# Will this change to a Trainium2 kernel pass its check?

The kernel runs 3 model parts in a row (unet, mamba780, pythia1b) on the 8 cores of one Trainium2 chip. It is written with Tile and Bass and kept as a source tree under src/, which a build step joins into one file. The check builds it, runs it in the instruction-level simulator with the race detector on, and compares the outputs with a reference. The source before the change passes.

## The change

~~~diff
--- a/src/schedule.py
+++ b/src/schedule.py
@@ -153,10 +153,8 @@
     k.sp.wait_ge(k.sem("mg.r24"), 64)
     stream.issue(k, pythia.L_PO, pythia.out(k) + pythia.down(k, 0) + pythia.down(k, 1))
     m_output.sum24(k, b[6])
-    rows.partial_send(k, 0)
     rows.partial_pe(k, 5, b[1], (k.sem("mg.t"), 3))
     rows.copy(k, 5, b[1])
-    rows.partial_send(k, 1)
     p_norm.mean(k, b[6][:, 312:336])
     rows.partial_pe(k, 6, b[2], (k.sem("mg.t"), 4))
     rows.copy(k, 6, b[2])
@@ -172,13 +170,15 @@
         p_qkv.project(k, i, out)
     rows.copy(k, 7, b[7])
     rows.copy(k, 8, b[5])
-    rows.partial_send(k, 2)
-    on_rank0_wait(k, "un.rows", GAIN, "y0.ok")
     k.pe.wait_ge(*rows.copied(k, 3))
     p_qkv.finish(k, b[4][:, 0:96], b[6][:, 0:48], b[0])
     k.pe.wait_ge(*rows.copied(k, 5))
     p_attention.scores(k, b[3], b[1])
     p_attention.softmax(k, b[1])
+    k.pool.wait_ge(*stream.loaded(k, pythia.L_DN1))
+    for j in range(3):
+        rows.partial_send(k, j)
+    on_rank0_wait(k, "un.rows", GAIN, "y0.ok")
     rows.squares_scale(k)
     ffn.up(k, b[0], range(0, 4))
     k.pe.wait_ge(k.sem("pq.dv"), 3)
@@ -187,15 +187,13 @@
     ffn.up(k, b[0], range(4, 8))
     load_table(k, GELU)
     ffn.gelu(k, b[0])
-    for j, bank in ((0, b[2]), (1, b[7])):
-        rows.finish(k, j, bank, rows.copied(k, 8))
-        rows.send(k, y1[j], j)
     p_output.partial(k, b[1])
     p_output.send(k, b[1])
 def last_rows(k, y1):
     b = k.ps
-    rows.finish(k, 2, b[5])
-    rows.send(k, y1[2], 2)
+    for j, bank in ((0, b[2]), (1, b[7]), (2, b[5])):
+        rows.finish(k, j, bank, rows.copied(k, 8))
+        rows.send(k, y1[j], j)
     rows.stored(k, 0)
     rows.stored(k, 1)
     p_output.rows(k, b[0])
~~~

## Review

The diff moves the calls of rows.partial_send, rows.finish and rows.send in src/schedule.py and adds a Pool wait on stream.loaded for L_DN1. What stands before and after each moved call in the code around the hunks?

~~~text
$ cat -n src/schedule.py | sed -n '130,209p'
130	    k.pe.wait_ge(k.sem("ms.dv"), 13)
131	    m_output.residual_rows(k, b[4], b[6])
132	    gate.gate(k, 1, b[5])
133	    rows.partial_pe(k, 0, b[7], (k.sem("mo.p24"), 1))
134	    rows.partial_pe(k, 1, b[5], (k.sem("mg.dv"), 2))
135	    p_prep.gains(k)
136	    rows.copy(k, 0, b[7])
137	    rows.copy(k, 1, b[5])
138	    m_output.residual_turn(k, b[0])
139	    gate.turn(k, 1, b[1])
140	    gate.gate(k, 0, b[3])
141	    rows.partial_pe(k, 2, b[4], (k.sem("mo.x"), 3))
142	    gate.turn(k, 0, b[2])
143	    rows.copy(k, 2, b[4])
144	    rows.squares_send(k)
145	    rows.partial_pe(k, 3, b[0], (k.sem("mo.x"), 4))
146	    rows.copy(k, 3, b[0])
147	    load_table(k, SQRT)
148	    rows.partial_pe(k, 4, b[3], (k.sem("mg.out"), 3))
149	    rows.copy(k, 4, b[3])
150	def pythia_layer(k, y1):
151	    b = k.ps
152	    k.sp.wait_ge(k.sem("mo.xp"), 1)
153	    k.sp.wait_ge(k.sem("mg.r24"), 64)
154	    stream.issue(k, pythia.L_PO, pythia.out(k) + pythia.down(k, 0) + pythia.down(k, 1))
155	    m_output.sum24(k, b[6])
156	    rows.partial_send(k, 0)
157	    rows.partial_pe(k, 5, b[1], (k.sem("mg.t"), 3))
158	    rows.copy(k, 5, b[1])
159	    rows.partial_send(k, 1)
160	    p_norm.mean(k, b[6][:, 312:336])
161	    rows.partial_pe(k, 6, b[2], (k.sem("mg.t"), 4))
162	    rows.copy(k, 6, b[2])
163	    p_norm.variance(k, b[6][:, 336:360])
164	    load_table(k, EXP)
165	    rows.partial_pe(k, 7, b[7], rows.copied(k, 0))
166	    rows.partial_pe(k, 8, b[5], rows.copied(k, 1))
167	    p_norm.affine(k, 0, "ha")
168	    p_norm.affine(k, 1, "hm")
169	    p_output.begin(k)
170	    k.pe.wait_ge(*rows.copied(k, 2))
171	    for i, out in enumerate((b[4][:, 0:48], b[4][:, 48:96], b[6][:, 0:48])):
172	        p_qkv.project(k, i, out)
173	    rows.copy(k, 7, b[7])
174	    rows.copy(k, 8, b[5])
175	    rows.partial_send(k, 2)
176	    on_rank0_wait(k, "un.rows", GAIN, "y0.ok")
177	    k.pe.wait_ge(*rows.copied(k, 3))
178	    p_qkv.finish(k, b[4][:, 0:96], b[6][:, 0:48], b[0])
179	    k.pe.wait_ge(*rows.copied(k, 5))
180	    p_attention.scores(k, b[3], b[1])
181	    p_attention.softmax(k, b[1])
182	    rows.squares_scale(k)
183	    ffn.up(k, b[0], range(0, 4))
184	    k.pe.wait_ge(k.sem("pq.dv"), 3)
185	    p_attention.turn(k, b[3], b[4])
186	    p_attention.mix(k, b[6])
187	    ffn.up(k, b[0], range(4, 8))
188	    load_table(k, GELU)
189	    ffn.gelu(k, b[0])
190	    for j, bank in ((0, b[2]), (1, b[7])):
191	        rows.finish(k, j, bank, rows.copied(k, 8))
192	        rows.send(k, y1[j], j)
193	    p_output.partial(k, b[1])
194	    p_output.send(k, b[1])
195	def last_rows(k, y1):
196	    b = k.ps
197	    rows.finish(k, 2, b[5])
198	    rows.send(k, y1[2], 2)
199	    rows.stored(k, 0)
200	    rows.stored(k, 1)
201	    p_output.rows(k, b[0])
202	    rows.stored(k, 2)
203	    k.pool.wait_ge(k.sem("po.own"), 64)
204	    on_rank0_wait(k, "po.y", GAIN, "y2.ok")
205	    for n in (3, 4):
206	        k.pool.wait_ge(*sent(k, n))
207	    k.pool.wait_ge(k.sem("mg.l"), 16 * 12)
208	    k.pool.wait_ge(k.sem("mr.l"), 16 * 3)
209	    sends_done(k, 5)
~~~

The read showed that partial_send for all three chunks now follows p_attention.softmax, and that finish and send for chunks 0 and 1 now follow p_output.partial and p_output.send. From the rows calls in src/schedule.py: which engine, tiles and semaphores does each of partial_send, finish, send and stored use in src/mamba/rows.py?

~~~text
$ cat -n src/mamba/rows.py | sed -n '1,80p'
1	from src.common.exchange import GAIN, deal, on_rank0_wait, to_rank0
2	from src.common.kernel import ALU, AXIS
3	from src.common.roots import by_pool
4	from src.mamba.config import CH, EPS, INNER, ROWS
5	BLOCKS = (2, 1, 0)
6	WHO = "ddadaaaaa"
7	def residual(k):
8	    s, p = k.sb, k.pool
9	    p.wait_ge(k.sem("un.y"), 4)
10	    deal(k, s["rx"][:, :, 0:1280], s["xt"][:, 0:3], "R (S a) i c -> S a i (R c)", k.sem("mr.x"), k.sem("mg.l"))
11	def repeat(k):
12	    k.pool.wait_ge(k.sem("mr.x"), 16)
13	    k.pool.tensor_copy(k.sb["rx"][:, :, 1280:CH], k.sb["rx"][:, :, 0:256]).then_inc(k.sem("mr.dup"), 1)
14	def spread(k, j, bank, *waits):
15	    s, i = k.sb, BLOCKS[j]
16	    for wait in ((k.sem("mr.dup"), 1), *waits):
17	        k.pe.wait_ge(*wait)
18	    for n in range(3):
19	        mm = k.pe.matmul(bank[32 * n : 32 * n + 32, :], s["eye_bf"][0:ROWS, 0:32], s["rx"][:, i, 512 * n : 512 * n + 512], tile_position=(0, 32 * n))
20	    mm.then_inc(k.sem("mr.sp"), 1)
21	    k.act.wait_ge(k.sem("mr.sp"), j + 1)
22	    k.act.copy(s["rxs"][:, i], bank[0:96, :]).then_inc(k.sem("mr.rx"), 1)
23	def squares_begin(k):
24	    k.pool.memset(k.sb["ssr"][:], 1.0)
25	def squares_send(k):
26	    k.pool.wait_ge(k.sem("mg.sq"), 3)
27	    for n in range(3):
28	        deal(k, k.sb["ssr"][32 * n : 32 * n + ROWS], k.sb["ssq"][:], "R (S a) i -> S a R i", k.sem("mr.s"), k.sem("mg.l"))
29	def squares_scale(k):
30	    v, dv, rs = k.dve, k.sem("mr.dv"), k.sb["rs"][:]
31	    v.wait_ge(k.sem("mr.s"), 48)
32	    v.tensor_reduce(rs, k.sb["ssr"][:].rearrange("p r i -> p i r"), AXIS.X, ALU.add).then_inc(dv, 1)
33	    v.wait_ge(dv, 1)
34	    v.tensor_scalar(rs, rs, 1.0 / INNER, EPS, ALU.mult, ALU.add).then_inc(dv, 1)
35	    k.pool.wait_ge(dv, 2)
36	    by_pool(k, rs).then_inc(k.sem("mr.pool"), 1)
37	def copied(k, x):
38	    return k.sem(f"mr.e{WHO[x]}"), WHO[: x + 1].count(WHO[x])
39	def partial_pe(k, x, bank, *waits):
40	    s, pe, i, n = k.sb, k.pe, BLOCKS[x // 3], x % 3
41	    for wait in ((k.sem("mg.t"), 2 + x // 3), *waits):
42	        pe.wait_ge(*wait)
43	    for m in range(3):
44	        mm = pe.matmul(bank[:], s["gT"][:, m, 128 * i : 128 * i + 128], s["wor"][:, m, 512 * n : 512 * n + 512], start=(m == 0), stop=(m == 2))
45	    mm.then_inc(k.sem("mr.pe"), 1)
46	def copy(k, x, bank):
47	    j, n = x // 3, x % 3
48	    eng = {"a": k.act, "d": k.dve}[WHO[x]]
49	    dst = (k.sb["pb"][:, j] if j < 2 else k.sb["pb2"][:])[:, 512 * n : 512 * n + 512]
50	    eng.wait_ge(k.sem("mr.pe"), x + 1)
51	    (eng.copy if WHO[x] == "a" else eng.tensor_copy)(dst, bank[:]).then_inc(copied(k, x)[0], 1)
52	def partial_send(k, j):
53	    k.pool.wait_ge(k.sem("mg.r24"), 64)
54	    for x in range(3 * j, 3 * j + 3):
55	        k.pool.wait_ge(*copied(k, x))
56	    src = k.sb["pb"][:, j] if j < 2 else k.sb["pb2"][:]
57	    deal(k, k.sb["rb"][:, BLOCKS[j]], src, "R (S a) c -> S (R a) c", k.sem(f"mr.r{j}"), k.sem("mr.l"))
58	def finish(k, j, bank, *waits):
59	    s, pe, v, i = k.sb, k.pe, k.dve, BLOCKS[j]
60	    for wait in ((k.sem(f"mr.r{j}"), 16), *waits):
61	        pe.wait_ge(*wait)
62	    for n in range(3):
63	        mm = pe.matmul(bank[32 * n : 32 * n + 32, :], s["pick"][:, 0:32], s["rb"][:, i, 512 * n : 512 * n + 512], tile_position=(0, 32 * n))
64	    mm.then_inc(k.sem("mr.fin"), 1)
65	    for wait in ((k.sem("mr.fin"), j + 1), (k.sem("mr.pool"), 1), (k.sem("mr.rx"), 3)):
66	        v.wait_ge(*wait)
67	    v.scalar_tensor_tensor(s["yb"][0:96, i], bank[0:96, :], s["rs"][:, i : i + 1], s["rxs"][:, i], ALU.mult, ALU.add).then_inc(k.sem("mr.y"), 1)
68	def send(k, dram, j):
69	    out = dram.rearrange("(s a) c -> s a c", s=8)
70	    def moves(r):
71	        return [(out[r, :, 512 * n : 512 * n + 512], k.sb["yb"][32 * n : 32 * n + ROWS, BLOCKS[j]]) for n in range(3)]
72	    k.pool.wait_ge(k.sem("mr.y"), j + 1)
73	    k.act.wait_ge(k.sem("mr.y"), j + 1)
74	    for dst, src in moves(0):
75	        k.act.dma_start(out=dst, in_=src).then_inc(k.sem(f"mo.own{j}"), 16)
76	    to_rank0(k, moves, f"mo.rows{j}")
77	def stored(k, j):
78	    k.pool.wait_ge(k.sem(f"mo.own{j}"), 48)
79	    on_rank0_wait(k, f"mo.rows{j}", GAIN, f"y1.{j}")
~~~

src/mamba/rows.py showed Pool deals pb and pb2 into rb, PE reads rb, and Pool sends yb. Open hazards: pb, pb2, rb, yb and rxs living longer, the Pool order, and banks b[2], b[7], b[5]. Following those tile names from rows.py: where are they placed or named in src/?

~~~text
$ grep -rnE '"(pb2?|rb|yb|rxs|rs|pick|xf|gelu|ge|po|wdn|dn1|ssr)"|L_DN1|L_PO\b' src
src/mamba/output.py:50:            mm = pe.matmul(bank[:, LAST * ch : LAST * ch + LAST], s["r24"][:, h, 128 * ch : 128 * ch + 128], s["pick"][0:96, 32 + 24 * h : 56 + 24 * h],
src/mamba/output.py:64:    v.tensor_tensor(s["xf"][:], y, s["rsb"][:].unsqueeze(1).to_broadcast([128, 12, LAST]), ALU.mult).then_inc(dv, 1)
src/mamba/output.py:67:    v.tensor_tensor(s["xT"][:, 0:12], s["xf"][:], s["xres"][:], ALU.add).then_inc(dv, 1)
src/mamba/rows.py:22:    k.act.copy(s["rxs"][:, i], bank[0:96, :]).then_inc(k.sem("mr.rx"), 1)
src/mamba/rows.py:24:    k.pool.memset(k.sb["ssr"][:], 1.0)
src/mamba/rows.py:28:        deal(k, k.sb["ssr"][32 * n : 32 * n + ROWS], k.sb["ssq"][:], "R (S a) i -> S a R i", k.sem("mr.s"), k.sem("mg.l"))
src/mamba/rows.py:30:    v, dv, rs = k.dve, k.sem("mr.dv"), k.sb["rs"][:]
src/mamba/rows.py:32:    v.tensor_reduce(rs, k.sb["ssr"][:].rearrange("p r i -> p i r"), AXIS.X, ALU.add).then_inc(dv, 1)
src/mamba/rows.py:49:    dst = (k.sb["pb"][:, j] if j < 2 else k.sb["pb2"][:])[:, 512 * n : 512 * n + 512]
src/mamba/rows.py:56:    src = k.sb["pb"][:, j] if j < 2 else k.sb["pb2"][:]
src/mamba/rows.py:57:    deal(k, k.sb["rb"][:, BLOCKS[j]], src, "R (S a) c -> S (R a) c", k.sem(f"mr.r{j}"), k.sem("mr.l"))
src/mamba/rows.py:63:        mm = pe.matmul(bank[32 * n : 32 * n + 32, :], s["pick"][:, 0:32], s["rb"][:, i, 512 * n : 512 * n + 512], tile_position=(0, 32 * n))
src/mamba/rows.py:67:    v.scalar_tensor_tensor(s["yb"][0:96, i], bank[0:96, :], s["rs"][:, i : i + 1], s["rxs"][:, i], ALU.mult, ALU.add).then_inc(k.sem("mr.y"), 1)
src/mamba/rows.py:71:        return [(out[r, :, 512 * n : 512 * n + 512], k.sb["yb"][32 * n : 32 * n + ROWS, BLOCKS[j]]) for n in range(3)]
src/mamba/plan.py:11:PLAN += pack("UG", 0, [("rx", (ROWS, 3, CH), BF), ("r24", (96, 2, CH), BF), ("link", (P, 384), BF), ("put2", (P, 2, 128), BF), ("pb", (P, 2, CH), BF),
src/mamba/plan.py:12:                       ("ssg24", (LAST, 8), F32), ("ssr", (96, 8, 3), F32)])
src/mamba/plan.py:13:PLAN += pack("UG", 9216, [("yb", (P, 3, 512), BF)])
src/mamba/plan.py:15:PLAN += pack("MA", 7680, [("rb", (P, 3, CH), BF)])
src/mamba/plan.py:19:PLAN += pack("UA", 19456, [("wcol", (P, 10), BF), ("pick", (P, 112), BF)])
src/mamba/plan.py:29:    ("rs", (96, 3), F32), ("rs24", (24, 1), F32), ("pickx", (P, 112), F32)])
src/mamba/plan.py:30:PLAN += pack("UG", 12288, [("pb2", (P, CH), BF)])
src/mamba/plan.py:31:PLAN += pack("MA", 16992, [("rxs", (96, 3, 512), BF)])
src/mamba/prep.py:47:    v.tensor_copy(s["pick"][:], s["pickx"][:]).then_inc(dv, 1)
src/pythia/norm.py:11:    x, xf = s["xT"][:, 0:OWN], s["xf"]
src/pythia/norm.py:30:    v.tensor_tensor(s["xh"][:], s["xf"][:], s["lnr"][:].unsqueeze(1).to_broadcast([128, OWN, TOK]), ALU.mult).then_inc(dv, 1)
src/pythia/output.py:5:from src.pythia.plan import L_DN0, L_DN1, L_PO
src/pythia/output.py:18:    for wait in ((k.sem("po.dv"), 2), (k.sem("pn.ac"), 1), loaded(k, L_PO), (k.sem("pa.dv"), 11)):
src/pythia/output.py:26:    for wait in (loaded(k, L_DN0), loaded(k, L_DN1), (k.sem("pf.ac"), 1)):
src/pythia/output.py:35:    v.tensor_copy(s["po"][:], bank[:]).then_inc(dv, 1)
src/pythia/output.py:38:        deal(k, s["rv"][:, g], s["po"][32 * g : 32 * g + TOK, :], "R (S a) c -> S (R a) c", k.sem("po.r"), k.sem("mg.l"))
src/pythia/output.py:43:    for lhs, rhs in ((s["pick"][0:TOK, 80:112], lambda g: s["rv"][:, g]), (s["ones_bf"][0:2, 0:32], lambda g: s["pbias"][:, 512 * g : 512 * g + 512])):
src/pythia/plan.py:15:    ("xf", (P, OWN, TOK), F32), ("xsq", (P, OWN, TOK), BF), ("xh", (P, OWN, TOK), BF), ("rsb", (P, TOK), F32), ("lnm", (P, TOK), F32), ("lnr", (P, TOK), F32),
src/pythia/plan.py:19:PLAN += pack("MA", 0, [("rv", (TOK, 4, 512), BF), ("po", (P, 512), BF), ("y2s", (P, 512), BF), ("smx", (TOK, 4), F32)])
src/pythia/plan.py:20:L_VP, L_UP0, L_UP1, L_PO, L_DN0, L_DN1 = range(MAMBA_LOADS, MAMBA_LOADS + 6)
src/schedule.py:154:    stream.issue(k, pythia.L_PO, pythia.out(k) + pythia.down(k, 0) + pythia.down(k, 1))
src/schedule.py:228:        k.sp.wait_ge(*stream.loaded(k, pythia.L_DN1))
~~~

The grep answered where the tiles sit: src/mamba/plan.py packs pb in UG, rb in MA at 7680, yb and pb2 in UG, and src/pythia/plan.py packs rv and po in MA from 0. Following those pack lines of src/mamba/plan.py: which tiles share the bytes of pb, pb2, rb, yb and rxs?

~~~text
$ cat -n src/mamba/plan.py | sed -n '1,36p'
1	from concourse import bass
2	from src.common.arena import pack
3	from src.common.kernel import BF, F32, P
4	from src.mamba.config import BC, CH, CHUNKS, EXTRA, HEADS, LAST, MINE, ROWS, U, WIDTH
5	from src.unet.plan import LOADS as UNET_LOADS
6	KC = CHUNKS + EXTRA
7	PLAN = pack("CONST", 4096, [("tri", (P, 128), F32), ("ones_f", (P, 128), F32), ("mask4", (P, 512), BF), ("mask_f", (P, 512), F32)])
8	PLAN += pack("MW", 0, [("wub", (P, KC, WIDTH), BF), ("wz", (P, KC, MINE), BF), ("wdt", (P, KC, HEADS), BF)])
9	PLAN += pack("CONST", 1632, [("tri_bf", (P, 128), BF), ("dah", (P, 18), BF), ("dal", (P, 18), BF), ("gT24", (P, 3, 32), BF)])
10	PLAN += pack("MO", 0, [("wor", (P, 3, CH), BF)])
11	PLAN += pack("UG", 0, [("rx", (ROWS, 3, CH), BF), ("r24", (96, 2, CH), BF), ("link", (P, 384), BF), ("put2", (P, 2, 128), BF), ("pb", (P, 2, CH), BF),
12	                       ("ssg24", (LAST, 8), F32), ("ssr", (96, 8, 3), F32)])
13	PLAN += pack("UG", 9216, [("yb", (P, 3, 512), BF)])
14	PLAN += pack("UG", 15360, [("p24", (96, 512), BF)])
15	PLAN += pack("MA", 7680, [("rb", (P, 3, CH), BF)])
16	PLAN += pack("UA", 6400, [
17	    ("E", (P, 18, 128), BF), ("vald", (P, 3, MINE), BF), ("vald2", (P, 2, MINE), BF), ("S1", (P, MINE), BF), ("S2", (P, MINE), BF),
18	    ("ysum", (P, 2, MINE), F32)])
19	PLAN += pack("UA", 19456, [("wcol", (P, 10), BF), ("pick", (P, 112), BF)])
20	PLAN += pack("UA", 2560, [("xrow", (LAST, CH), BF), ("xres", (P, 12, LAST), BF)])
21	PLAN += pack("MA", 0, [("sq", (P, CHUNKS, 384), BF)])
22	PLAN += pack("MA", 0, [("sz", (P, 3, MINE), BF), ("mg", (P, 3, MINE), BF), ("gT", (P, 3, 384), BF), ("sqj", (P, MINE), BF)])
23	PLAN += pack("MA", 7680, [("Rb", (P, 384), F32), ("uS", (P, 5, 392), BF), ("valT", (P, 3, 384), BF), ("putT", (P, 384), BF), ("getT", (P, 384), BF)])
24	PLAN += pack("MA", 16992, [
25	    ("dg", (P, 20, 128), BF), ("dskip", (P, 3, 128), BF), ("mvrow", (17, 128), BF), ("trow", (4, 640), BF), ("brow3", (1, 18), BF),
26	    ("gcol", (P, 17), F32), ("tapc", (P, 20), F32), ("b18", (P, 18), F32), ("skc", (P, 3), F32), ("rst", (P, 3), F32),
27	    ("dx", (P, 18), F32), ("dl", (P, 18), F32), ("dt", (P, 18), F32), ("da", (P, 18), F32), ("na", (P, 6), F32), ("nrl", (P, 18), F32),
28	    ("tot", (P, 18), F32), ("er", (P, 18), F32), ("de", (P, 18), F32), ("et", (P, 18), F32), ("ssq", (P, 3), F32),
29	    ("rs", (96, 3), F32), ("rs24", (24, 1), F32), ("pickx", (P, 112), F32)])
30	PLAN += pack("UG", 12288, [("pb2", (P, CH), BF)])
31	PLAN += pack("MA", 16992, [("rxs", (96, 3, 512), BF)])
32	FIRST = UNET_LOADS
33	L_U, L_UX, L_BC, L_BCX, L_KP, L_Z, L_ZX, L_O = range(FIRST, FIRST + 8)
34	LOADS = FIRST + 8
35	def _rows(dst, src):
36	    by = src.rearrange("(r q) n -> r q n", q=160)
~~~

The src grep named src/pythia/plan.py line 19 as the pack of rv and po in MA, and line 20 as the load numbers. Which Pythia tiles are packed over the UG and MA bytes of pb, pb2, rb and yb, and at which offsets?

~~~text
$ cat -n src/pythia/plan.py | sed -n '1,50p'
1	from src.common.arena import pack
2	from src.common.kernel import BF, F32, P
3	from src.mamba.plan import L_KP, LOADS as MAMBA_LOADS
4	from src.pythia.config import CHUNKS, HEAD, NROWS, OWN, TOK, UP
5	PLAN = pack("PK", 0, [("kT", (P, 2, TOK, 128), BF), ("pwq", (P, CHUNKS, HEAD), BF), ("pwk", (P, CHUNKS, HEAD), BF), ("pwv", (P, CHUNKS, HEAD), BF),
6	                      ("vp", (P, TOK, HEAD), BF)])
7	PLAN += pack("MA", 0, [("kp", (P, TOK, HEAD), BF)])
8	PLAN += pack("UW", 0, [("wup", (P, CHUNKS, 128 * UP), BF)])
9	PLAN += pack("UW", 0, [("pbias", (2, 2048), BF)])
10	PLAN += [("wdown", (P, UP, 2048), BF, "MW", 0), ("pwo", (P, 2, 2048), BF, "MW", 32768)]
11	PLAN += pack("SPARE", 3584, [("prow", (NROWS, 128), BF), ("pcol", (P, NROWS), F32), ("rot", (64, 64), BF)])
12	PLAN += pack("UA", 1280, [("y2row", (TOK, 2048), BF)])
13	PLAN += pack("UA", 6400, [
14	    ("xT", (P, CHUNKS, TOK), BF), ("ha", (P, CHUNKS, TOK), BF), ("hm", (P, CHUNKS, TOK), BF), ("pgain", (P, 4, CHUNKS, TOK), BF), ("pt1", (P, CHUNKS, TOK), BF),
15	    ("xf", (P, OWN, TOK), F32), ("xsq", (P, OWN, TOK), BF), ("xh", (P, OWN, TOK), BF), ("rsb", (P, TOK), F32), ("lnm", (P, TOK), F32), ("lnr", (P, TOK), F32),
16	    ("dgs", (TOK, TOK), F32), ("qk", (P, 2, 2, TOK), BF), ("vT", (P, 2, TOK), F32), ("prod", (P, 2, TOK), F32), ("sS", (P, TOK), F32),
17	    ("pe1", (TOK, 130), BF), ("pT", (P, TOK), BF), ("dg2", (TOK, 2, TOK), F32), ("rp", (P, 2, TOK), F32), ("mixT", (P, 2, 32), BF),
18	    ("upb", (P, UP, TOK), F32), ("hid", (P, UP, TOK), BF), ("eye8", (P, 128), BF)])
19	PLAN += pack("MA", 0, [("rv", (TOK, 4, 512), BF), ("po", (P, 512), BF), ("y2s", (P, 512), BF), ("smx", (TOK, 4), F32)])
20	L_VP, L_UP0, L_UP1, L_PO, L_DN0, L_DN1 = range(MAMBA_LOADS, MAMBA_LOADS + 6)
21	def _thirds(dst, src, cuts):
22	    return [(dst[:, a:b], src[:, a:b]) for a, b in zip(cuts, cuts[1:])]
23	def _rows(x):
24	    return x.rearrange("(k p) n -> p k n", p=128)
25	def early(k):
26	    past = k.ins["pythia1b_k_past"].rearrange("b o s e -> s (b o) e")
27	    return [_thirds(k.sb["kp"], past, (0, 8, 16, 24))]
28	def attention(k, x, a, b):
29	    return [(k.sb[f"pw{x}"][:, a:b], _rows(k.ins[f"pythia1b_w_{x}"])[:, a:b])]
30	def values(k):
31	    return [_thirds(k.sb["vp"], k.ins["pythia1b_v_past"].rearrange("b o s e -> s (b o) e"), (0, 8, 16, 24))]
32	def up(k, half):
33	    cuts = (0, 3, 6, 8) if half == 0 else (8, 11, 14, 16)
34	    return [_thirds(k.sb["wup"], _rows(k.ins["pythia1b_w_up"]), cuts)]
35	def down(k, half):
36	    cuts = (0, 2, 3, 4) if half == 0 else (4, 6, 7, 8)
37	    return [_thirds(k.sb["wdown"], _rows(k.ins["pythia1b_w_down"]), cuts)]
38	def out(k):
39	    o, w = _rows(k.ins["pythia1b_w_o"]), k.sb["pwo"]
40	    return [[(w[:, 0], o[:, 0]), (w[:, 1, 0:1024], o[:, 1, 0:1024]), (w[:, 1, 1024:2048], o[:, 1, 1024:2048])]]
~~~

The plans place rv, po, y2s in MA from 0, the same start as sz, mg, gT, and kp; pb2 and yb share UG bytes with r24. If rv is filled from other cores, the mr.r waits before that send may have guarded mg and gT. From line 38 of src/pythia/output.py: what do partial and send wait for now?

~~~text
$ cat -n src/pythia/output.py | sed -n '1,65p'
1	from src.common.exchange import deal, to_rank0
2	from src.common.kernel import ALU
3	from src.common.stream import issue_by, loaded
4	from src.pythia.config import TOK, UP
5	from src.pythia.plan import L_DN0, L_DN1, L_PO
6	GROUPS = range(4)
7	def begin(k):
8	    k.dve.tensor_scalar(k.sb["eye8"][:], k.sb["eye"][:], 0.125, None, ALU.mult).then_inc(k.sem("po.dv"), 1)
9	    k.dve.memset(k.sb["mixT"][:, :, TOK:32], 0.0).then_inc(k.sem("po.dv"), 1)
10	def biases(k):
11	    k.sp.wait_ge(k.sem("pf.pe"), 1)
12	    issue_by(k.sp, k.sem("w.b"), [(k.sb["pbias"][i : i + 1, :], k.ins[f"pythia1b_{x}"].unsqueeze(0)) for i, x in enumerate(("b_o", "b_down"))])
13	def partial(k, bank):
14	    s, pe = k.sb, k.pe
15	    def add(g, lhs, rhs, a, b, start=False, stop=False):
16	        n = lhs.shape[1]
17	        return pe.matmul(bank[32 * g : 32 * g + n, a:b], lhs, rhs, start=start, stop=stop, skip_group_check=True, tile_position=(0, 32 * g))
18	    for wait in ((k.sem("po.dv"), 2), (k.sem("pn.ac"), 1), loaded(k, L_PO), (k.sem("pa.dv"), 11)):
19	        pe.wait_ge(*wait)
20	    for m in range(2):
21	        for g in GROUPS:
22	            add(g, s["mixT"][:, m], s["pwo"][:, m, 512 * g : 512 * g + 512], 0, 512, start=(m == 0))
23	    for i in range(4):
24	        for g in GROUPS:
25	            add(g, s["xT"][:, 4 * g + i], s["eye8"][:], 128 * i, 128 * i + 128)
26	    for wait in (loaded(k, L_DN0), loaded(k, L_DN1), (k.sem("pf.ac"), 1)):
27	        pe.wait_ge(*wait)
28	    for j in range(UP):
29	        for g in GROUPS:
30	            mm = add(g, s["hid"][:, j], s["wdown"][:, j, 512 * g : 512 * g + 512], 0, 512, stop=(j == UP - 1))
31	    mm.then_inc(k.sem("po.pe"), 1)
32	def send(k, bank):
33	    s, v, p, dv = k.sb, k.dve, k.pool, k.sem("po.dv")
34	    v.wait_ge(k.sem("po.pe"), 1)
35	    v.tensor_copy(s["po"][:], bank[:]).then_inc(dv, 1)
36	    p.wait_ge(dv, 3)
37	    for g in GROUPS:
38	        deal(k, s["rv"][:, g], s["po"][32 * g : 32 * g + TOK, :], "R (S a) c -> S (R a) c", k.sem("po.r"), k.sem("mg.l"))
39	def rows(k, bank):
40	    s, pe, v, n = k.sb, k.pe, k.dve, TOK // 8
41	    pe.wait_ge(k.sem("po.r"), 64)
42	    pe.wait_ge(k.sem("w.b"), 32)
43	    for lhs, rhs in ((s["pick"][0:TOK, 80:112], lambda g: s["rv"][:, g]), (s["ones_bf"][0:2, 0:32], lambda g: s["pbias"][:, 512 * g : 512 * g + 512])):
44	        for g in GROUPS:
45	            mm = pe.matmul(bank[32 * g : 32 * g + 32, :], lhs, rhs(g), start=(lhs.shape[0] == TOK), stop=(lhs.shape[0] == 2), skip_group_check=True,
46	                           tile_position=(0, 32 * g))
47	    mm.then_inc(k.sem("po.pe"), 1)
48	    v.wait_ge(k.sem("po.pe"), 2)
49	    v.tensor_copy(s["y2s"][:], bank[:]).then_inc(k.sem("po.dv"), 1)
50	    def moves(r):
51	        return [(s["y2row"][n * r : n * r + n, 512 * g : 512 * g + 512], s["y2s"][32 * g : 32 * g + n, :]) for g in GROUPS]
52	    for eng in (k.pool, k.act):
53	        eng.wait_ge(k.sem("po.dv"), 4)
54	    issue_by(k.act, k.sem("po.own"), moves(0))
55	    to_rank0(k, moves, "po.y")
~~~

The plans left open which tiles at MA from 0 are still read when a peer writes rv. Following the names sz, mg, gT and sqj of line 22 of src/mamba/plan.py, and the counts mg.sq and mg.t: where is each accessed, and on which engine?

~~~text
$ grep -rnE '"(sz|mg|gT|sqj|kp|sq)"|mg\.(sq|t|out|dv|r24)"|MINE =|MINE,|mr\.s"|^(TOK|CH|MINE|HEADS|ROWS)\b|"(MA|UG)":|\("(MA|UG)"' src
src/mamba/proj.py:2:from src.mamba.config import BC, MINE, U
src/mamba/norm.py:8:    y, sq = k.sb["yT"], k.sb["sq"]
src/mamba/norm.py:22:            mm = pe.matmul(bank[:, i : i + 1], s["sq"][:, ch, 128 * i : 128 * i + 128], s["wcol"][:, ch : ch + 1], start=(ch == 0), stop=(ch == 9))
src/mamba/config.py:2:HEADS, HEAD = 6, 64
src/mamba/config.py:3:MINE = HEADS * HEAD
src/mamba/config.py:5:ROWS = 16
src/mamba/output.py:30:    pe.wait_ge(k.sem("mg.t"), 1)
src/mamba/output.py:38:    here, sent = k.sem("mg.r24"), k.sem("mg.l")
src/mamba/output.py:39:    p.wait_ge(k.sem("mg.sq"), 1)
src/mamba/output.py:47:    pe.wait_ge(k.sem("mg.r24"), 64)
src/mamba/output.py:53:    v.wait_ge(k.sem("mg.r24"), 64)
src/mamba/rows.py:26:    k.pool.wait_ge(k.sem("mg.sq"), 3)
src/mamba/rows.py:28:        deal(k, k.sb["ssr"][32 * n : 32 * n + ROWS], k.sb["ssq"][:], "R (S a) i -> S a R i", k.sem("mr.s"), k.sem("mg.l"))
src/mamba/rows.py:31:    v.wait_ge(k.sem("mr.s"), 48)
src/mamba/rows.py:41:    for wait in ((k.sem("mg.t"), 2 + x // 3), *waits):
src/mamba/rows.py:44:        mm = pe.matmul(bank[:], s["gT"][:, m, 128 * i : 128 * i + 128], s["wor"][:, m, 512 * n : 512 * n + 512], start=(m == 0), stop=(m == 2))
src/mamba/rows.py:53:    k.pool.wait_ge(k.sem("mg.r24"), 64)
src/mamba/gate.py:7:    k.act.activation(k.sb["sz"][:, c], bank[:, 0:MINE], ACT.Identity, scale=k.sb["rst"][:, c : c + 1]).then_inc(k.sem("mg.z"), 1)
src/mamba/gate.py:10:    k.act.activation(k.sb["sz"][:, c], k.sb["sz"][:, c], ACT.Silu).then_inc(k.sem("mg.ac"), 1)
src/mamba/gate.py:18:        v.tensor_tensor(s["ysum"][:, c - 1], y, s["ysum"][:, c - 1], ALU.add).then_inc(k.sem("mg.dv"), 1)
src/mamba/gate.py:19:        v.wait_ge(k.sem("mg.dv"), 3 - c)
src/mamba/gate.py:21:    v.tensor_tensor(s["mg"][:, c], y, s["sz"][:, c], ALU.mult).then_inc(k.sem("mg.out"), 1)
src/mamba/gate.py:22:    a.wait_ge(k.sem("mg.out"), 3 - c)
src/mamba/gate.py:24:        a.wait_ge(k.sem("mg.sq"), 2 - c)
src/mamba/gate.py:25:    a.activation(s["sqj"][:], s["mg"][:, c], ACT.Square, accum_out=s["ssq"][:, c : c + 1]).then_inc(k.sem("mg.sq"), 1)
src/mamba/gate.py:29:    pe.wait_ge(k.sem("mg.out"), n)
src/mamba/gate.py:30:    turn_blocks(k, zip(columns(b, 3), columns(s["mg"][:, c], 3))).then_inc(k.sem("mg.pe"), 1)
src/mamba/gate.py:35:        v.tensor_tensor(s["gT24"][:, :, 0:24], src[:, :, 104:128], gain.to_broadcast([128, 3, 24]), ALU.mult).then_inc(k.sem("mg.t"), 1)
src/mamba/gate.py:36:    v.tensor_tensor(s["gT"][:, :, 128 * c : 128 * c + 128], src, gain.to_broadcast([128, 3, 128]), ALU.mult).then_inc(k.sem("mg.t"), 1)
src/mamba/plan.py:4:from src.mamba.config import BC, CH, CHUNKS, EXTRA, HEADS, LAST, MINE, ROWS, U, WIDTH
src/mamba/plan.py:11:PLAN += pack("UG", 0, [("rx", (ROWS, 3, CH), BF), ("r24", (96, 2, CH), BF), ("link", (P, 384), BF), ("put2", (P, 2, 128), BF), ("pb", (P, 2, CH), BF),
src/mamba/plan.py:13:PLAN += pack("UG", 9216, [("yb", (P, 3, 512), BF)])
src/mamba/plan.py:14:PLAN += pack("UG", 15360, [("p24", (96, 512), BF)])
src/mamba/plan.py:15:PLAN += pack("MA", 7680, [("rb", (P, 3, CH), BF)])
src/mamba/plan.py:21:PLAN += pack("MA", 0, [("sq", (P, CHUNKS, 384), BF)])
src/mamba/plan.py:22:PLAN += pack("MA", 0, [("sz", (P, 3, MINE), BF), ("mg", (P, 3, MINE), BF), ("gT", (P, 3, 384), BF), ("sqj", (P, MINE), BF)])
src/mamba/plan.py:23:PLAN += pack("MA", 7680, [("Rb", (P, 384), F32), ("uS", (P, 5, 392), BF), ("valT", (P, 3, 384), BF), ("putT", (P, 384), BF), ("getT", (P, 384), BF)])
src/mamba/plan.py:24:PLAN += pack("MA", 16992, [
src/mamba/plan.py:30:PLAN += pack("UG", 12288, [("pb2", (P, CH), BF)])
src/mamba/plan.py:31:PLAN += pack("MA", 16992, [("rxs", (96, 3, 512), BF)])
(56 lines in all)
~~~

The imports of src/mamba/rows.py take deal, to_rank0 and on_rank0_wait from src/common/exchange.py, and the diff calls stream.loaded. Does deal write into peers' SBUF, and what flow control stands in it?

~~~text
$ grep -rnE . src/common/exchange.py
1:from concourse.bass import Dst, RemoteDMATransfer
2:from concourse.replica_groups import get_cc_xor_peer_info
3:from src.common.kernel import CORES
4:PIECES = 64
5:def to_all(k, dst, src, pattern, arrived, local, **sizes):
6:    return k.pool.remote_dma_broadcast_einops(dst, src, remote_sem=arrived, local_sem=local, repeat=pattern, sizes=sizes or None)
7:def deal(k, dst, src, pattern, arrived, local):
8:    return k.pool.remote_dma_broadcast_einops(dst, src, remote_sem=arrived, local_sem=local, rearrange=pattern)
9:def arrival(k, n, piece):
10:    return k.sem(f"ag{n % 2}{piece}")
11:def sent(k, n):
12:    return k.sem(f"agl{n % 2}"), PIECES * (n // 2 + 1)
13:def gather160(k, n, buf, wide, fold, cut, sem, value):
14:    width = wide.shape[1]
15:    js = width // 128
16:    local = k.sem(f"agl{n % 2}")
17:    def straight(piece, a, b):
18:        to_all(k, buf[:, 0:8, a:b], wide[:, a:b], "R p t -> S p R t", arrival(k, n, piece), local)
19:    k.pool.wait_ge(sem, value - 1)
20:    straight("A", 0, cut)
21:    k.pool.wait_ge(sem, value)
22:    for h in range(2):
23:        to_all(k, buf[:, 8 + h, 0:width], fold[h : 32 * js : 2, :], "R (j c) t -> S (R c) (j t)", arrival(k, n, "F"), local, j=js)
24:    straight("B", cut, width)
25:def engines(rank):
26:    mask = get_cc_xor_peer_info(rank, rank).peer_dma_mask
27:    return [e for e in range(16) if mask >> e & 1]
28:GAIN = sum(len(engines(r)) for r in range(1, CORES))
29:def to_rank0(k, moves, sem):
30:    for arm in k.pool.switch_core_id(n=128):
31:        r = arm.logical % CORES
32:        if r == 0:
33:            k.pool.nop()
34:            continue
35:        peer = get_cc_xor_peer_info(arm.logical, r)
36:        assert peer.peer_dma_mask == sum(1 << e for e in engines(r))
37:        pieces = [([src], [Dst(dst, rid=peer.peer_routing_id, pnc=peer.peer_pid, write_sem=k.sem(sem))]) for dst, src in moves(r)]
38:        k.pool.remote_dma_fused([RemoteDMATransfer(dma_engine_mask=peer.peer_dma_mask, pieces=pieces)], local_sem=k.sem("p2p"))
39:def on_rank0_wait(k, sem, value, ready):
40:    for arm in k.pool.switch_core_id(n=128):
(52 lines in all)
~~~

The greps placed rv over mg in MA: p_output.send waits on po.dv 3 before its deals, and no flow control showed in the lines printed from exchange.py. Following deal and to_all there: which other transfers between cores exist, so which arrivals tell a sender how far a peer's PE has come?

~~~text
$ grep -rnE '\b(deal|to_all|to_rank0|gather160|remote_dma\w*|all_core\w*|barrier)\(|on_rank0_wait\(' src
src/mamba/output.py:40:    to_all(k, s["ssg24"][:].unsqueeze(2), s["ssq"][128 - LAST : 128, 2:3], "R p i -> S p R i", here, sent)
src/mamba/output.py:43:        to_all(k, s["r24"][:, :, 512 * n : 512 * n + 512], s["p24"][32 * n : 32 * n + LAST, :], "R (h a) c -> S (R a) h c", here, sent, h=2)
src/mamba/rows.py:10:    deal(k, s["rx"][:, :, 0:1280], s["xt"][:, 0:3], "R (S a) i c -> S a i (R c)", k.sem("mr.x"), k.sem("mg.l"))
src/mamba/rows.py:28:        deal(k, k.sb["ssr"][32 * n : 32 * n + ROWS], k.sb["ssq"][:], "R (S a) i -> S a R i", k.sem("mr.s"), k.sem("mg.l"))
src/mamba/rows.py:57:    deal(k, k.sb["rb"][:, BLOCKS[j]], src, "R (S a) c -> S (R a) c", k.sem(f"mr.r{j}"), k.sem("mr.l"))
src/mamba/rows.py:76:    to_rank0(k, moves, f"mo.rows{j}")
src/mamba/rows.py:79:    on_rank0_wait(k, f"mo.rows{j}", GAIN, f"y1.{j}")
src/pythia/output.py:38:        deal(k, s["rv"][:, g], s["po"][32 * g : 32 * g + TOK, :], "R (S a) c -> S (R a) c", k.sem("po.r"), k.sem("mg.l"))
src/pythia/output.py:55:    to_rank0(k, moves, "po.y")
src/schedule.py:176:    on_rank0_wait(k, "un.rows", GAIN, "y0.ok")
src/schedule.py:204:    on_rank0_wait(k, "po.y", GAIN, "y2.ok")
src/common/exchange.py:5:def to_all(k, dst, src, pattern, arrived, local, **sizes):
src/common/exchange.py:6:    return k.pool.remote_dma_broadcast_einops(dst, src, remote_sem=arrived, local_sem=local, repeat=pattern, sizes=sizes or None)
src/common/exchange.py:7:def deal(k, dst, src, pattern, arrived, local):
src/common/exchange.py:8:    return k.pool.remote_dma_broadcast_einops(dst, src, remote_sem=arrived, local_sem=local, rearrange=pattern)
src/common/exchange.py:13:def gather160(k, n, buf, wide, fold, cut, sem, value):
src/common/exchange.py:18:        to_all(k, buf[:, 0:8, a:b], wide[:, a:b], "R p t -> S p R t", arrival(k, n, piece), local)
src/common/exchange.py:23:        to_all(k, buf[:, 8 + h, 0:width], fold[h : 32 * js : 2, :], "R (j c) t -> S (R c) (j t)", arrival(k, n, "F"), local, j=js)
src/common/exchange.py:29:def to_rank0(k, moves, sem):
src/common/exchange.py:38:        k.pool.remote_dma_fused([RemoteDMATransfer(dma_engine_mask=peer.peer_dma_mask, pieces=pieces)], local_sem=k.sem("p2p"))
src/common/exchange.py:39:def on_rank0_wait(k, sem, value, ready):
src/unet/output.py:15:    gather160(k, 4, s["yT"], s["x0"][:, 0:384], s["x1"], CUT, y, 2)
src/unet/output.py:31:    to_rank0(k, lambda r: [(rows_view(dram)[:, :, MINE * r : MINE * r + MINE], k.sb["xt"][:])], "un.rows")
src/unet/conv.py:42:    gather160(k, n, k.sb[buf], k.sb["h0"][:], k.sb["h1"], CUT, k.sem("un.h"), 2 * n + 2)
src/unet/load.py:14:    k.pool.remote_dma_hostgen_rebase()
~~~

The earlier grep named src/mamba/gate.py lines 22 to 30 as readers of mg. With mr.s fired by mg.sq 3, the order of PE's turn of chunk 0 against that count decides the rv hazard. What do gate and turn wait for and increment?

~~~text
$ cat -n src/mamba/gate.py | sed -n '1,40p'
1	from src.common.kernel import ACT, ALU, BF
2	from src.common.turn import columns, turn as turn_blocks
3	from src.mamba.config import MINE
4	def copy_z(k, c, bank):
5	    k.act.wait_ge(k.sem("mj.pe"), 11 - c)
6	    k.act.wait_ge(k.sem("mn.pool"), 1)
7	    k.act.activation(k.sb["sz"][:, c], bank[:, 0:MINE], ACT.Identity, scale=k.sb["rst"][:, c : c + 1]).then_inc(k.sem("mg.z"), 1)
8	def silu(k, c):
9	    k.act.wait_ge(k.sem("mg.z"), 3 - c)
10	    k.act.activation(k.sb["sz"][:, c], k.sb["sz"][:, c], ACT.Silu).then_inc(k.sem("mg.ac"), 1)
11	def gate(k, c, bank):
12	    s, v, a = k.sb, k.dve, k.act
13	    v.wait_ge(k.sem("ms.pe"), 10 - 2 * c)
14	    v.wait_ge(k.sem("mg.ac"), 3 - c)
15	    y = bank[:, 0:MINE]
16	    if c:
17	        v.wait_ge(k.sem("ms.dv"), 14 - c)
18	        v.tensor_tensor(s["ysum"][:, c - 1], y, s["ysum"][:, c - 1], ALU.add).then_inc(k.sem("mg.dv"), 1)
19	        v.wait_ge(k.sem("mg.dv"), 3 - c)
20	        y = s["ysum"][:, c - 1]
21	    v.tensor_tensor(s["mg"][:, c], y, s["sz"][:, c], ALU.mult).then_inc(k.sem("mg.out"), 1)
22	    a.wait_ge(k.sem("mg.out"), 3 - c)
23	    if c < 2:
24	        a.wait_ge(k.sem("mg.sq"), 2 - c)
25	    a.activation(s["sqj"][:], s["mg"][:, c], ACT.Square, accum_out=s["ssq"][:, c : c + 1]).then_inc(k.sem("mg.sq"), 1)
26	def turn(k, c, bank):
27	    s, pe, v, n = k.sb, k.pe, k.dve, 3 - c
28	    b = bank[:].bitcast(BF)
29	    pe.wait_ge(k.sem("mg.out"), n)
30	    turn_blocks(k, zip(columns(b, 3), columns(s["mg"][:, c], 3))).then_inc(k.sem("mg.pe"), 1)
31	    v.wait_ge(k.sem("mg.pe"), n)
32	    src = b[:, 0:384].rearrange("p (m t) -> p m t", m=3)
33	    gain = s["gcol"][:, 14:17].unsqueeze(2)
34	    if c == 2:
35	        v.tensor_tensor(s["gT24"][:, :, 0:24], src[:, :, 104:128], gain.to_broadcast([128, 3, 24]), ALU.mult).then_inc(k.sem("mg.t"), 1)
36	    v.tensor_tensor(s["gT"][:, :, 128 * c : 128 * c + 128], src, gain.to_broadcast([128, 3, 128]), ALU.mult).then_inc(k.sem("mg.t"), 1)
~~~

The diff puts a Pool wait on stream.loaded for L_DN1 in front of partial_send, and src/pythia/output.py imports loaded from src/common/stream.py. Can a load's semaphore be reused so the count is ambiguous, and can the loads depend on anything Pool does later?

~~~text
$ cat -n src/common/stream.py | sed -n '1,60p'
1	RING = 8
2	TURN = 48
3	def ring(k, i):
4	    return k.sem(f"w{i % RING}")
5	def loaded(k, i):
6	    return ring(k, i), TURN * (i // RING + 1)
7	def issue(k, first, loads):
8	    for i, parts in enumerate(loads, first):
9	        assert len(parts) == 3
10	        if i >= RING:
11	            k.sp.wait_ge(ring(k, i), TURN * (i // RING))
12	        for dst, src in parts:
13	            k.sp.dma_start(out=dst, in_=src).then_inc(ring(k, i), 16)
14	def issue_by(eng, sem, parts):
15	    for dst, src in parts:
16	        eng.dma_start(out=dst, in_=src).then_inc(sem, 16)
~~~

The Pool queue order is a second hazard: turn and mix may lean on Pool, now behind the L_DN1 wait. From the calls p_attention.softmax, turn and mix in src/schedule.py: which Pool waits and Pool instructions stand in the Pythia files?

~~~text
$ grep -rnE 'k\.pool|by_pool|pool\b|sem\("pa\.|\bp\.(wait_ge|tensor|dma|mem)' src/pythia
src/pythia/output.py:18:    for wait in ((k.sem("po.dv"), 2), (k.sem("pn.ac"), 1), loaded(k, L_PO), (k.sem("pa.dv"), 11)):
src/pythia/output.py:33:    s, v, p, dv = k.sb, k.dve, k.pool, k.sem("po.dv")
src/pythia/output.py:36:    p.wait_ge(dv, 3)
src/pythia/output.py:52:    for eng in (k.pool, k.act):
src/pythia/attention.py:6:    s, pe, v, ap, dv, qk = k.sb, k.pe, k.dve, k.sem("pa.pe"), k.sem("pa.dv"), k.sb["qk"]
src/pythia/attention.py:23:    s, v, a, ap, dv, mx = k.sb, k.dve, k.act, k.sem("pa.pe"), k.sem("pa.dv"), k.sb["smx"]
src/pythia/attention.py:27:    a.activation(s["pe1"][:, 0 : PAST + 1], bank[0:TOK, 0 : PAST + 1], ACT.Exp, bias=mx[:, 0:1], accum_out=mx[:, 1:2]).then_inc(k.sem("pa.ac"), 1)
src/pythia/attention.py:28:    v.wait_ge(k.sem("pa.ac"), 1)
src/pythia/attention.py:35:    s, pe, v, ap, dv = k.sb, k.pe, k.dve, k.sem("pa.pe"), k.sem("pa.dv")
src/pythia/attention.py:36:    pe.wait_ge(k.sem("pa.ac"), 1)
src/pythia/attention.py:48:    s, pe, v, ap, dv = k.sb, k.pe, k.dve, k.sem("pa.pe"), k.sem("pa.dv")
~~~

The stream lines showed loaded as a ring count, and src/pythia lines showed no Pool step in attention; the gate lines showed squares and turn of mg wait separately on mg.out. Between mr.s and po.r the transfer grep gave the mr.r arrivals of src/mamba/rows.py:57, which follow a peer's PE partials, but p_output.partial and p_output.send do not wait for them. Does the check report the unguarded rv write over mg?

## Verdict

1. The change puts p_output.partial and p_output.send before every rows.finish, and moves partial_send after softmax.
2. src/pythia/output.py:38 deals po into rv of all cores. rv (src/pythia/plan.py:19) takes MA bytes 0 to 4096 (4*512*2). src/mamba/plan.py:22 puts mg at 2304 (3*384*2) to 4608, so mg[0] at 2304 to 3072 is overwritten.
3. Peer PE reads mg[0] in gate.turn (gate.py:29-30), after mg.out 3.
4. Before, PE waited mr.r0 and mr.r1 in finish ahead of po.pe. Those arrivals follow the peers' copies of x 0 to 5; partial 4 stands after turn 0 on PE. This guarded mg.
5. Now partial waits for local counts (output.py:18, 26), and send for po.dv 3. Of peers, the sender knows mg.r24 and mr.s. mr.s follows mg.sq 3 (rows.py:26), an ACT square that is not ordered with PE's turn 0. The deal is therefore unordered with that read. This weighs most.
6. gT starts at 4608, beyond rv; local po over gT follows PE's partials in order.
7. Pool order: L_DN1 is issued by SP after mo.xp and mg.r24; the attention lines have no Pool step, so no cycle is seen. The ring count of L_DN1, the last of the loads in the plan, is likely unambiguous.
8. yb and pb2 share UG with r24, but their writes come no earlier. Banks b[2], b[7], b[5] are held longer; ffn and gelu use b[0]. Likely safe, though the ffn file was not opened.

Forecast: data race.

## The check

~~~text
tile_stack_unet_mamba780_pythia1b.py: 39 modules, 1889 lines
E   concourse.bass_interp.WorkerRaceCondition: Worker process crashed during simulation: 1 (exit code 1), 2 (exit code 1), 3 (exit code 1), 4 (exit code 1), 5 (exit code 1), 6 (exit code 1), 7 (exit code 1), 8 (exit code 1)
E   Worker 1 raised bass_rust.RaceCondition: Multi-core race on timed_kernel/rv_251: prior op issued by core 0, current op issued by core 6 (detected on core 0)
E   WRITE(timed_kernel/rv_251) without proper synchronization with prior op READ(timed_kernel/mg_179) which is core 0 PE instruction #1154, but this WRITE is only synchronized with core 0 PE instructions through #1149.
E   Prior Instruction I-2563 :  PE Matmult out=[dt.bfloat16@bank2_set+128:[[1024, 128], [1, 128]]] in=[dt.bfloat16@timed_kernel/eye_bf_97_set:[[128, 128], [1, 128]], dt.bfloat16@timed_kernel/mg_179_set+128:[[1152, 128], [1, 128]]] start_tensor_calc=True stop_tensor_calc=True is_transpose=True tile_size=(128, 128) tile_position=(0, 0)  layer=timed_kernel
E   Current Instruction I-3478 :  PL RemoteDMABroadcastHostgenTriggerAnt out=[dt.bfloat16@timed_kernel/rv_251_set+1024:[[2048, 24], [1, 512]]] in=[dt.bfloat16@timed_kernel/po_252_set+32768:[[512, 24], [1, 512]]] contiguous_bytes=1024 remote_sem=228 remote_sem_name=po_r local_sem_update=SyncUpdate(sync_type='semaphore', id=179, ant_name='mg_l', update_mode='sem-add-imm', update_value=16, update_reg=None) src_stride_d=786432 src_stride_i=262144 src_stride_j=0 dst_stride_s=786432 dst_stride_i=262144 dst_stride_j=0 dim_i=3 dim_j=1 dst_shared=False cce=0 cce_dtype=0 replica_group_size=8 port_peer_only=False  layer=timed_kernel
E   Prior READ AP: PhysicalAccessPattern(ap=[[1152, 128], [1, 128]], offset=128, dtype=dt.bfloat16, dynamic_ap_info=None, memref='timed_kernel/mg_179', memsetref='timed_kernel/mg_179_set', shape_register=None, bass_ap=None)
E   Current WRITE AP: PhysicalAccessPattern(ap=[[2048, 3], [1, 512]], offset=37888, dtype=dt.bfloat16, dynamic_ap_info=None, memref='timed_kernel/rv_251', memsetref='timed_kernel/rv_251_set', shape_register=None, bass_ap=None)
E   Shadow view of prior READ:1104
E   Shadow view of current WRITE:2679
E   Prior Instruction Traceback:
E     File "test_sim_stack_unet_mamba780_pythia1b.py", line 1161, in test_tile_stack_unet_mamba780_pythia1b
E       _rtest()
E     File "test_sim_stack_unet_mamba780_pythia1b.py", line 867, in test_tile_stack_unet_mamba780_pythia1b
E       _ret = tile_stack_unet_mamba780_pythia1b_kernel(tc, ins, outs)
E     File "src/main.py:9, in tile_stack_unet_mamba780_pythia1b_kernel
E       schedule__run(common_kernel__Kernel(tc, ins, outs))
E     File "src/schedule.py:222, in schedule__run
E       schedule__mamba_layer(k, y0)
E     File "src/schedule.py:142, in schedule__mamba_layer
E       mamba_gate__turn(k, 0, b[2])
E     File "src/mamba/gate.py:30, in mamba_gate__turn
E       common_turn__turn(k, zip(common_turn__columns(b, 3), common_turn__columns(s["mg"][:, c], 3))).then_inc(k.sem("mg.pe"), 1)
E     File "src/common/turn.py:5, in common_turn__turn
E       instruction = k.pe.transpose(dst, src, eye[0:n, 0:n])
E   Current Instruction Traceback:
E     File "test_sim_stack_unet_mamba780_pythia1b.py", line 1161, in test_tile_stack_unet_mamba780_pythia1b
E       _rtest()
E     File "test_sim_stack_unet_mamba780_pythia1b.py", line 867, in test_tile_stack_unet_mamba780_pythia1b
E       _ret = tile_stack_unet_mamba780_pythia1b_kernel(tc, ins, outs)
E     File "src/main.py:9, in tile_stack_unet_mamba780_pythia1b_kernel
E       schedule__run(common_kernel__Kernel(tc, ins, outs))
E     File "src/schedule.py:223, in schedule__run
E       schedule__pythia_layer(k, y1)
E     File "src/schedule.py:191, in schedule__pythia_layer
E       pythia_output__send(k, b[1])
E     File "src/pythia/output.py:38, in pythia_output__send
E       common_exchange__deal(k, s["rv"][:, g], s["po"][32 * g : 32 * g + pythia_config__TOK, :], "R (S a) c -> S (R a) c", k.sem("po.r"), k.sem("mg.l"))
E     File "src/common/exchange.py:8, in common_exchange__deal
E       return k.pool.remote_dma_broadcast_einops(dst, src, remote_sem=arrived, local_sem=local, rearrange=pattern)
E     File "concourse/bass.py", line 830, in remote_dma_broadcast_einops
E   (The other workers' errors are in this exception's `raised`, and on stderr.)
1 failed
~~~

## Finding the cause

The check answered that core 6's write to rv races with core 0's PE transpose of mg in turn of chunk 0, ordered only through PE instruction 1149 against 1154. An arrival of mr.r1 reports a peer's copies 3 to 5. Are mr.r semaphores cleared or used elsewhere?

~~~text
$ grep -rnE 'mr\.r|sem_clear|clear\(|def sends_done|def sem|p2p' src
src/mamba/rows.py:22:    k.act.copy(s["rxs"][:, i], bank[0:96, :]).then_inc(k.sem("mr.rx"), 1)
src/mamba/rows.py:57:    deal(k, k.sb["rb"][:, BLOCKS[j]], src, "R (S a) c -> S (R a) c", k.sem(f"mr.r{j}"), k.sem("mr.l"))
src/mamba/rows.py:60:    for wait in ((k.sem(f"mr.r{j}"), 16), *waits):
src/mamba/rows.py:65:    for wait in ((k.sem("mr.fin"), j + 1), (k.sem("mr.pool"), 1), (k.sem("mr.rx"), 3)):
src/schedule.py:125:    rows.spread(k, 2, b[1], (k.sem("mr.rx"), 1))
src/common/exchange.py:38:        k.pool.remote_dma_fused([RemoteDMATransfer(dma_engine_mask=peer.peer_dma_mask, pieces=pieces)], local_sem=k.sem("p2p"))
src/common/exchange.py:46:def sends_done(k, calls):
src/common/exchange.py:50:            k.pool.wait_ge(k.sem("p2p"), calls * len(engines(r)))
src/common/kernel.py:20:    def sem(self, name):
~~~

The grep answered that the arrivals mr.r0 to mr.r2 come from src/mamba/rows.py line 57 and are waited for at line 60; no clear matched in src/. The count 16 at line 60 is one full deal. Does a Pool wait on mr.r1 ahead of p_output.send order the rv writes after the peers' PE transposes of mg?

The message names core 6's deal of po into rv (src/pythia/output.py:38) against core 0's PE transpose of mg (src/mamba/gate.py:30, called at src/schedule.py:142). rv fills MA bytes 0 to 4096 and mg[0] lies at 2304 to 3072. Before the change, PE waited for mr.r0 and mr.r1 in rows.finish ahead of p_output.partial, so po.pe, po.dv 3 and the deal followed the peers' partial sends. Send 1 follows copies 3 to 5, whose matmuls stand on PE after turn 0. The change moved both finish calls into last_rows, behind p_output.send. The arrival mr.s follows mg.sq 3, an ACT square not ordered with the transpose. The moved finish loop set the race off.

~~~diff
--- a/src/schedule.py
+++ b/src/schedule.py
@@ -188,6 +188,7 @@
     load_table(k, GELU)
     ffn.gelu(k, b[0])
     p_output.partial(k, b[1])
+    k.pool.wait_ge(k.sem("mr.r1"), 16)
     p_output.send(k, b[1])
 def last_rows(k, y1):
     b = k.ps
~~~

The check likely passes: Pool holds the deals of po until each peer's partial 1 has arrived, which follows that peer's PE transposes of mg. Each core issues its own partial sends earlier on Pool, so the wait likely closes no cycle, and the late finish stays.

~~~text
tile_stack_unet_mamba780_pythia1b.py: 39 modules, 1890 lines
Relative error of output 0 in the simulator: 2.766e-03
Relative error of output 1 in the simulator: 4.697e-03
Relative error of output 2 in the simulator: 5.557e-03
1 passed
~~~

## Why

In src/pythia/output.py, send deals po into rv on every core. rv takes MA bytes 0 to 4096, and mg[0] lies at 2304 to 3072. Before the change, PE waited in rows.finish for mr.r0 and mr.r1 ahead of p_output.partial; a peer's send for mr.r1 follows its copies 3 to 5, whose matmuls stand on its PE after the turn of chunk 0. The change moved both finish calls behind the deal. The check raised RaceCondition: core 6's write to rv against core 0's PE transpose reading mg. With one added Pool wait for mr.r1 at 16 before p_output.send, the check passed.

In these runs, the deal into rv raced with a peer's transpose of mg when no wait for mr.r1 stood ahead of it, and held when PE or Pool waited for mr.r1 first.

Read before the verdict: src/schedule.py:130-209, src/mamba/rows.py:1-80, src/mamba/plan.py:1-36, src/pythia/plan.py:1-50, src/pythia/output.py:1-65, src/mamba/gate.py:1-40, src/common/stream.py:1-60.
